# Will this change to a Trainium2 kernel pass its check?

The kernel runs 3 model parts in a row (gemma270, modernb, openelm) on the 8 cores of one Trainium2 chip. It is written with Tile and Bass and kept as a source tree under src/, which a build step joins into one file. The check builds it, runs it in the instruction-level simulator with the race detector on, and compares the outputs with a reference. The source before the change passes.

## The change

~~~diff
--- a/src/common/to_first.py
+++ b/src/common/to_first.py
@@ -15,12 +15,13 @@
         yield rank, arm.logical - rank
 def open_sends(core, outs, sems):
     return core.tc.collective(replica_groups=ALL_CORES, shared_outs=[t[:] for t in outs], sems=sems, stream="first", alternate_barrier_sems=True)
-def to_first(core, whole, place, src, then=None):
+def to_first(core, whole, moves, then=None):
     with open_sends(core, [whole], 1) as cc:
         for rank, first in arms(core):
-            send(cc, first + rank, first, place(rank), src, cc.sems[0])
+            for place, src in moves:
+                send(cc, first + rank, first, place(rank), src, cc.sems[0])
             if rank == 0:
-                total = sum(route(first + r, first)[1].bit_count() for r in range(CORES))
+                total = len(moves) * sum(route(first + r, first)[1].bit_count() for r in range(CORES))
                 cc.wait_inc(cc.sems[0], total, acquire=[whole[:]])
                 if then:
                     then()
--- a/src/gemma270/output.py
+++ b/src/gemma270/output.py
@@ -1,7 +1,7 @@
 from src.common.arena import view
 from src.common.hw import BF16
 from src.common.to_first import to_first
-from src.gemma270.config import DIM_TILES
+from src.gemma270.config import DIM_TILES, GROUPS, TOKENS
 def rows(core, g, banks):
     nc, n = core.nc, g.size // 2
     y, rows = core.tile("g.y" + g.tag), core.tile("g.y_rows" + g.tag)
@@ -12,11 +12,11 @@
         for k in range(DIM_TILES):
             nc.tensor.transpose(ps[0:n, k, :], part[:, k, s, :], core.tile("ident")[:])
         copy(rows[:, s, :], ps[0:n].rearrange("p k f -> p (k f)"))
-def send(core, g):
-    nc, rows = core.nc, core.tile("g.y_rows" + g.tag)
-    whole = nc.dram_tensor("y0" + g.tag, [8 * g.size, 640], BF16)
-    place = whole[:, :].rearrange("(i r s) f -> r i (s f)", r=8, s=2)
-    out = core.outs[0][8 * g.first : 8 * (g.first + g.size), :]
-    store = lambda: nc.gpsimd.dma_start(out=out, in_=whole[:, :])
-    to_first(core, whole, lambda r: place[r], rows[:].rearrange("p s f -> p (s f)"), store)
+def send(core):
+    nc = core.nc
+    whole = nc.dram_tensor("y0", [8 * TOKENS, 640], BF16)
+    def move(g):
+        place = whole[8 * g.first : 8 * (g.first + g.size), :].rearrange("(i r s) f -> r i (s f)", r=8, s=2)
+        return lambda r: place[r], core.tile("g.y_rows" + g.tag)[:].rearrange("p s f -> p (s f)")
+    to_first(core, whole, [move(g) for g in GROUPS], lambda: nc.gpsimd.dma_start(out=core.outs[0][:, :], in_=whole[:, :]))
 
--- a/src/modernb/output.py
+++ b/src/modernb/output.py
@@ -9,5 +9,5 @@
     whole = nc.dram_tensor("y1", [8 * TOKENS, 768], BF16)
     place = whole[:, :].rearrange("(c p) f -> c p f", c=8)
     store = lambda: nc.gpsimd.dma_start(out=core.outs[1][:, :], in_=whole[:, :])
-    to_first(core, whole, lambda r: place[r], rows[:], store)
+    to_first(core, whole, [(lambda r: place[r], rows[:])], store)
 
--- a/src/openelm/ffn.py
+++ b/src/openelm/ffn.py
@@ -25,5 +25,5 @@
     end = feed_forward(core, "o.ffn", steps, ALL_SEQS, RING, hid, ACT.Silu, h, (bank, OUT_BANK))
     core.warm.fill(end[0], 4000)
     nc.vector.tensor_tensor(part[:], acc.rearrange("p o n -> p (o n)"), core.tile("o.x2_own")[:], ALU.add)
-    to_first(core, parts, lambda r: parts[:, r, :], part[:])
+    to_first(core, parts, [(lambda r: parts[:, r, :], part[:])])
 
--- a/src/schedule.py
+++ b/src/schedule.py
@@ -120,8 +120,7 @@
     core.stream.hold(core.tile("m.near_keys"), core.tile("m.near_vals"))
     core.stream.queue([w_q, o_plan.cache(core)[1], w_ox, w_oy])
     with behind(core, arrived(core, core.tile("m.near_keys"), core.tile("m.near_vals"))):
-        for g in (A, B):
-            g_output.send(core, g)
+        g_output.send(core)
     m_attend.attend(core)
     core.stream.release("m.w_o")
     with behind(core, *m_ffn.ffn(core)):
~~~

## Review

The diff turns two collectives of the gemma270 output into one that sends a list of moves and waits for len(moves) times a bit count. The first hunk lies in src/common/to_first.py: how does send route the data, and what does each send add to cc.sems[0]?

~~~text
$ cat -n src/common/to_first.py | sed -n '1,60p'
1	from concourse import mybir
2	from concourse.libnrt import CoreAddress, get_dma_mask_from_physical
3	from concourse.replica_groups import logical_to_physical_core_id
4	from src.common.hw import ALL_CORES, CORES
5	NODE = 128
6	def route(a, b):
7	    here, there = (logical_to_physical_core_id(x) for x in (a, b))
8	    return CoreAddress.from_physical(there), get_dma_mask_from_physical(here, there)
9	def send(cc, a, b, out, src, sem):
10	    to, engines = route(a, b)
11	    cc.remote_dma(out, src, remote_sem=sem, pid=to.pnc, routing_id=to.rid, dma_engine_mask=engines)
12	def arms(core):
13	    for arm in core.tc.SwitchCoreId([mybir.EngineType.Pool], n=NODE):
14	        rank = arm.logical % CORES
15	        yield rank, arm.logical - rank
16	def open_sends(core, outs, sems):
17	    return core.tc.collective(replica_groups=ALL_CORES, shared_outs=[t[:] for t in outs], sems=sems, stream="first", alternate_barrier_sems=True)
18	def to_first(core, whole, place, src, then=None):
19	    with open_sends(core, [whole], 1) as cc:
20	        for rank, first in arms(core):
21	            send(cc, first + rank, first, place(rank), src, cc.sems[0])
22	            if rank == 0:
23	                total = sum(route(first + r, first)[1].bit_count() for r in range(CORES))
24	                cc.wait_inc(cc.sems[0], total, acquire=[whole[:]])
25	                if then:
26	                    then()
27	def from_last(core, whole, spare, src):
28	    with open_sends(core, [whole, spare], 2) as cc:
29	        for rank, first in arms(core):
30	            if rank == CORES - 1:
31	                for s in range(CORES):
32	                    send(cc, first + rank, first + s, whole[:], src(s), cc.sems[0])
33	            send(cc, first + rank, first + rank, spare[:], src(0), cc.sems[1])
34	            for sem, a, tile in ((cc.sems[0], CORES - 1, whole), (cc.sems[1], rank, spare)):
35	                cc.wait_inc(sem, route(first + a, first + rank)[1].bit_count(), acquire=[tile[:]])
36	def to_neighbours(core, moves):
37	    with open_sends(core, [m[0] for m in moves], len(moves)) as cc:
38	        for rank, first in arms(core):
39	            others = [r for r in (rank - 1, rank + 1) if 0 <= r < CORES]
40	            for sem, (_, before, behind, src) in zip(cc.sems, moves):
41	                for r in others:
42	                    send(cc, first + rank, first + r, behind if r < rank else before, src, sem)
43	            total = sum(route(first + r, first + rank)[1].bit_count() for r in others)
44	            for sem, (tile, *_) in zip(cc.sems, moves):
45	                cc.wait_inc(sem, total, acquire=[tile[:]])
~~~

Lines 6-11 route each send by a DMA engine mask from the core pair alone, and line 23 counts mask bits, one sum per tile sent; what one send adds is not shown. The last hunk replaces the loop over A and B in src/schedule.py by one call. What stands before and after it, and are both groups' rows written by then?

~~~text
$ cat -n src/schedule.py | sed -n '74,150p'
74	        last = g_qkv.queries(core, 0, B)
75	    core.stream.release("g0.w_k", "g0.w_v", "g0.w_q")
76	    with behind(core, turned, sent):
77	        g_load.mask(core)
78	    with behind(core, *last, sent):
79	        late_gains(core)
80	        late_tables(core)
81	    second_layer(core, *first_layer(core))
82	def first_layer(core):
83	    stretches.first(core)
84	    _, q = stretches.behind_a(core, 0, Ffn(core, 0, A), g_qkv.tables(core, 1))
85	    ex = g_qkv.exchange(core, 1)
86	    g_qkv.send(core, 1, A, ex)
87	    core.stream.release("g0.w_o")
88	    ffn = Ffn(core, 0, B, guests=lambda pipe: q.guests(pipe, [0]))
89	    core.stream.release(*g_plan.gated_weights(0))
90	    return ffn, ex
91	def second_layer(core, before, ex):
92	    _, q = stretches.behind_b(core, 1, before)
93	    g_qkv.send(core, 1, B, ex)
94	    ex.close()
95	    core.stream.hold(core.tile("g1.keysB"), core.tile("g1.valsB"))
96	    core.stream.release("g1.w_k", "g1.w_v", "g1.w_q")
97	    ffn = Ffn(core, 1, A, guests=lambda pipe: q.guests(pipe, [0, 1]))
98	    stretches.behind_a(core, 1, ffn)
99	    m_qkv.take(core, core.nc.gpsimd)
100	    for name in ("m.q", "o.q", "m.near_keys", "m.near_vals"):
101	        core.nc.gpsimd.memset(core.tile(name)[:], 0.0)
102	    ex = m_qkv.exchange(core)
103	    core.stream.release("g1.w_o")
104	    ffn = Ffn(core, 1, B)
105	    core.stream.release(*g_plan.gated_weights(1))
106	    with behind(core, *stretches.last(core, ffn)):
107	        m_qkv.swap(core, ex)
108	        ex.close()
109	        ffn.add(warm=False)
110	        g_output.rows(core, A, (0, 3))
111	def modernb(core):
112	    w_q, w_k, w_v, w_ox, w_oy, *rest = o_plan.weights(core.ins)
113	    core.stream.hold(core.tile("m.rows_in"))
114	    core.stream.queue([w_k, w_v])
115	    end = m_qkv.front(core)
116	    m_qkv.send(core)
117	    with behind(core, *end):
118	        g_output.rows(core, B, (4, 2))
119	    core.stream.release("m.w_k", "m.w_v", "m.w_q")
120	    core.stream.hold(core.tile("m.near_keys"), core.tile("m.near_vals"))
121	    core.stream.queue([w_q, o_plan.cache(core)[1], w_ox, w_oy])
122	    with behind(core, arrived(core, core.tile("m.near_keys"), core.tile("m.near_vals"))):
123	        for g in (A, B):
124	            g_output.send(core, g)
125	    m_attend.attend(core)
126	    core.stream.release("m.w_o")
127	    with behind(core, *m_ffn.ffn(core)):
128	        m_output.hand_on(core)
129	        core.stream.hold(core.tile("o.rows_in"))
130	        core.stream.queue(rest)
131	        m_output.send(core)
132	        for n in range(5):
133	            o_cache.key_columns(core, n)
134	    core.stream.release("m.w_gate", "m.w_up", "m.w_down", "o.k_past")
135	def openelm(core):
136	    o_qkv.take(core)
137	    o_cache.value_rows(core)
138	    core.stream.release("o.v_past")
139	    values = o_qkv.values(core, o_qkv.qkv(core))
140	    o_qkv.place(core)
141	    for copy in values:
142	        core.nc.scalar.copy(*copy)
143	    o_attend.attend(core)
144	    o_project.project_out(core)
145	    o_ffn.ffn(core)
146	    o_output.finish(core)
147	def run(tc, stack, ins, outs):
148	    arena = Arena(tc, stack, buffers(), STAGES)
149	    scratch = stack.enter_context(tc.sbuf_pool(name="scratch", bufs=2))
150	    core = core_module.Core(tc, ins, outs, arena, scratch)
~~~

Rows of A are made at line 110 and rows of B at line 118, both before the sends at line 124; later lines 129 and 131 hold o.rows_in and send modernb's output. The hunk imports GROUPS and TOKENS from src/gemma270/config.py and slices at 8 * g.first. Does GROUPS cover TOKENS, in what order and sizes, and do both names exist?

~~~text
$ cat -n src/gemma270/config.py | sed -n '1,50p'
1	LAYERS = 2
2	DIM_TILES = 5
3	DIM = 640
4	HEADS = 4
5	HEAD = 256
6	HIDDEN_TILES = 16
7	EPS = 1e-6
8	TOKENS = 160
9	class Group:
10	    def __init__(self, tag, first, size, hidden_step, **banks):
11	        self.tag, self.first, self.size = tag, first, size
12	        self.cols = slice(first, first + size)
13	        self.blocks = size // 32
14	        self.first_block = first // 32
15	        self.key_tiles = size // 16
16	        self.hidden_step = hidden_step
17	        self.out_bank, self.sum_bank, self.query_banks = banks["out"], banks["sums"], banks["queries"]
18	A = Group("A", 0, 64, 4, out=3, sums=3, queries=(6,))
19	B = Group("B", 64, 96, 2, out=2, sums=1, queries=(6, 2))
20	GROUPS = (A, B)
21	HIDDEN_BANKS = (0, 1, 7)
22	KEY_BANK, VALUE_BANK = 4, 5
23	G_A, G_QN, G_KN, G_A2, G_M, G_M2 = 0, 10, 14, 18, 28, 38
24	def gain_row(ins, name, first, count):
25	    return ins[f"gemma270_{name}"].rearrange("l (k p) -> (l k) p", p=128), first, count, 1
26	def early_gains(ins):
27	    return [gain_row(ins, *x) for x in (("g_a", G_A, 10), ("g_kn", G_KN, 4), ("g_qn", G_QN, 4))]
28	def late_gains(ins):
29	    return [gain_row(ins, *x) for x in (("g_a2", G_A2, 10), ("g_m", G_M, 10), ("g_m2", G_M2, 10))]
~~~

The tile g.y_rows with the group's tag is the source of each send, and it may be placed over other tiles. For g.y, GROUPS and y_rows in src: where is that tile placed, and which lines use the names?

~~~text
$ grep -rnE 'y_rows|"g\.y|GROUPS|"m\.near|to_first\b' src
src/modernb/output.py:2:from src.common.to_first import from_last, to_first
src/modernb/output.py:5:    rows = core.tile("m.y_rows")
src/modernb/output.py:8:    nc, rows = core.nc, core.tile("m.y_rows")
src/modernb/output.py:12:    to_first(core, whole, lambda r: place[r], rows[:], store)
src/modernb/plan.py:26:        Buf("m.near_keys", [2, DIM_TILES, n], BF16, "g1.behindA", "m.att"),
src/modernb/plan.py:27:        Buf("m.near_vals", [768], BF16, "g1.behindA", "m.att"),
src/modernb/plan.py:32:        Buf("m.y_rows", [768], BF16, "m.ffn", "end", parts=n),
src/modernb/ffn.py:44:    out, n = core.tile("m.y_rows"), HALF * 128
src/modernb/qkv.py:5:from src.common.to_first import to_neighbours
src/schedule.py:100:    for name in ("m.q", "o.q", "m.near_keys", "m.near_vals"):
src/schedule.py:120:    core.stream.hold(core.tile("m.near_keys"), core.tile("m.near_vals"))
src/schedule.py:122:    with behind(core, arrived(core, core.tile("m.near_keys"), core.tile("m.near_vals"))):
src/common/to_first.py:18:def to_first(core, whole, place, src, then=None):
src/gemma270/config.py:20:GROUPS = (A, B)
src/gemma270/output.py:3:from src.common.to_first import to_first
src/gemma270/output.py:7:    y, rows = core.tile("g.y" + g.tag), core.tile("g.y_rows" + g.tag)
src/gemma270/output.py:16:    nc, rows = core.nc, core.tile("g.y_rows" + g.tag)
src/gemma270/output.py:21:    to_first(core, whole, lambda r: place[r], rows[:].rearrange("p s f -> p (s f)"), store)
src/gemma270/plan.py:4:from src.gemma270.config import A, DIM_TILES, GROUPS, HIDDEN_TILES, LAYERS, TOKENS
src/gemma270/plan.py:19:    for g in GROUPS:
src/gemma270/plan.py:21:        b.append(Buf("g.y" + g.tag, [DIM_TILES, g.size], BF16, "g1.postB", "m.qkv"))
src/gemma270/plan.py:22:        b.append(Buf("g.y_rows" + g.tag, [2, 640], BF16, "g1.postB", "end", parts=g.size // 2))
src/gemma270/plan.py:26:        for k, g in enumerate(GROUPS):
src/gemma270/load.py:4:from src.gemma270.config import GROUPS
src/gemma270/load.py:17:        for g in GROUPS:
src/gemma270/qkv.py:7:from src.gemma270.config import DIM, DIM_TILES, EPS, G_A, G_KN, G_QN, GROUPS, HEAD, KEY_BANK, VALUE_BANK
src/gemma270/qkv.py:20:    return Exchange(core, [core.tile(f"g{i}.{t}{g.tag}") for g in GROUPS for t in ("keys", "vals")], 4)
src/openelm/output.py:7:    parts, y, rows = core.tile("o.parts"), core.tile("o.y"), core.tile("o.y_rows")
src/openelm/plan.py:31:        Buf("o.y_rows", [1536], BF16, "end", "end", parts=ALL_SEQS),
src/openelm/ffn.py:5:from src.common.to_first import to_first
src/openelm/ffn.py:28:    to_first(core, parts, lambda r: parts[:, r, :], part[:])
~~~

GROUPS is A (first 0, size 64) and B (first 64, size 96), which cover TOKENS 160; both y_rows live from g1.postB to end (src/gemma270/plan.py:22). The number of collectives on stream "first" falls by one, so alternating semaphores may change pairing. Where does lib/concourse implement alternate_barrier_sems and the waits?

~~~text
$ grep -rnE 'alternate_barrier_sems|def wait_inc|def remote_dma|def collective\b|class .*Collective' lib/concourse
(library or docs, not printed)
~~~

The grep pointed to lib/concourse/tile.py 603-763 for the collective context and wait_inc, 1108 for remote_dma and 1857-2293 for the alternating sets. From line 603: which semaphores does one context share with the next?

~~~text
$ cat -n lib/concourse/tile.py | sed -n '603,682p'
(library or docs, not printed)
~~~

The same grep pointed to line 727 for wait_inc. Does its body or text demand one exact count, and may several sends on one semaphore from one core come before a single wait?

~~~text
$ cat -n lib/concourse/tile.py | sed -n '727,806p'
(library or docs, not printed)
~~~

The lines read of wait_inc show no bound on the count; its text asks a core to announce a set of arrivals only once it has traced its own sends that belong to that set. Among the users in src, which other collectives, streams and slot counts stand near this one?

~~~text
$ grep -rnE 'collective|open_sends|to_first\(|from_last\(|to_neighbours\(|Exchange\b|stream="|wait_inc|remote_dma|dram_tensor|\barrived\(|num_.*sem' src
src/modernb/output.py:6:    from_last(core, core.tile("o.rows_in"), core.tile("o.rows_spare"), lambda s: rows[40 + 3 * s : 43 + 3 * s, :])
src/modernb/output.py:9:    whole = nc.dram_tensor("y1", [8 * TOKENS, 768], BF16)
src/modernb/output.py:12:    to_first(core, whole, lambda r: place[r], rows[:], store)
src/modernb/qkv.py:1:from src.common.exchange import Exchange
src/modernb/qkv.py:10:    return Exchange(core, [core.tile("m.rows_in")], 1)
src/modernb/qkv.py:157:    to_neighbours(core, [(keys, keys[:, 0], keys[:, 1], k[:]), (vals, low, high, v[:])])
src/schedule.py:122:    with behind(core, arrived(core, core.tile("m.near_keys"), core.tile("m.near_vals"))):
src/common/to_first.py:11:    cc.remote_dma(out, src, remote_sem=sem, pid=to.pnc, routing_id=to.rid, dma_engine_mask=engines)
src/common/to_first.py:16:def open_sends(core, outs, sems):
src/common/to_first.py:17:    return core.tc.collective(replica_groups=ALL_CORES, shared_outs=[t[:] for t in outs], sems=sems, stream="first", alternate_barrier_sems=True)
src/common/to_first.py:18:def to_first(core, whole, place, src, then=None):
src/common/to_first.py:19:    with open_sends(core, [whole], 1) as cc:
src/common/to_first.py:24:                cc.wait_inc(cc.sems[0], total, acquire=[whole[:]])
src/common/to_first.py:27:def from_last(core, whole, spare, src):
src/common/to_first.py:28:    with open_sends(core, [whole, spare], 2) as cc:
src/common/to_first.py:35:                cc.wait_inc(sem, route(first + a, first + rank)[1].bit_count(), acquire=[tile[:]])
src/common/to_first.py:36:def to_neighbours(core, moves):
src/common/to_first.py:37:    with open_sends(core, [m[0] for m in moves], len(moves)) as cc:
src/common/to_first.py:45:                cc.wait_inc(sem, total, acquire=[tile[:]])
src/common/exchange.py:3:def arrived(core, *tiles):
src/common/exchange.py:6:class Exchange:
src/common/exchange.py:9:        self.cc = self.stack.enter_context(core.tc.collective(replica_groups=ALL_CORES, shared_outs=[o[:] for o in outs], sems=sems))
src/common/exchange.py:14:        inc = self.cc.remote_dma_broadcast_einops(dst, src, remote_sem=sem, repeat=pattern, sizes=sizes or None)
src/common/exchange.py:15:        self.cc.wait_inc(sem, inc, acquire=[whole[:]])
src/common/exchange.py:20:        inc = self.cc.remote_dma_broadcast_einops(dst[:], src, remote_sem=sem, rearrange=pattern, sizes=sizes or None)
src/common/exchange.py:21:        self.cc.wait_inc(sem, inc, acquire=[dst[:]])
src/gemma270/output.py:17:    whole = nc.dram_tensor("y0" + g.tag, [8 * g.size, 640], BF16)
src/gemma270/output.py:21:    to_first(core, whole, lambda r: place[r], rows[:].rearrange("p s f -> p (s f)"), store)
src/gemma270/qkv.py:3:from src.common.exchange import Exchange
src/gemma270/qkv.py:20:    return Exchange(core, [core.tile(f"g{i}.{t}{g.tag}") for g in GROUPS for t in ("keys", "vals")], 4)
src/openelm/project.py:3:from src.common.exchange import Exchange
src/openelm/project.py:15:    ex = Exchange(core, [whole], 1)
src/openelm/ffn.py:28:    to_first(core, parts, lambda r: parts[:, r, :], part[:])
~~~

The grep in lib pointed to lib/concourse/tile.py line 1108 for remote_dma. Does remote_dma bound sizes, and how does it order two sends of one collective?

~~~text
$ cat -n lib/concourse/tile.py | sed -n '1108,1180p'
(library or docs, not printed)
~~~

The listing shows stream "first" used through to_first, from_last and to_neighbours, and Exchange collectives without a stream. The lines of remote_dma itself forward one mask and the collective's order token, and check that the destination is declared in shared_outs; they check no size. The earlier grep also pointed to lib/concourse/tile.py 2059 and 2065. How do ring slots advance when one collective fewer is opened?

~~~text
$ cat -n lib/concourse/tile.py | sed -n '2059,2138p'
(library or docs, not printed)
~~~

The wait total for two moves is twice the mask-bit sum at src/common/to_first.py line 23, added to what the slot already counts. Is there in lib/concourse an upper bound on a semaphore value or on a wait, and how many bits does one core pair's mask hold?

~~~text
$ grep -rnE 'def get_dma_mask_from_physical|MAX_SEM|SEM(APHORE)?_MAX|max_sem|ring_slots|COLLECTIVE_SEM|collective_sem.*= |NUM_COLLECTIVE' lib/concourse
(library or docs, not printed)
~~~

Lines 2115-2128 advance the ring by the slots taken, so later collectives sit one slot earlier; lib/concourse/tile_rust.pyi:551 names 8 as a default count. No value bound or mask width was shown. In src/common/exchange.py, reached from the Exchange listing: what does arrived order ahead of the send, and when do Exchange slots get their waits?

~~~text
$ cat -n src/common/exchange.py | sed -n '1,40p'
1	from contextlib import ExitStack
2	from src.common.hw import ALL_CORES
3	def arrived(core, *tiles):
4	    pool = core.nc.gpsimd
5	    return pool.keepalive_nop([pool.lower_ap(t[:]) for t in tiles])
6	class Exchange:
7	    def __init__(self, core, outs, sems):
8	        self.stack = ExitStack()
9	        self.cc = self.stack.enter_context(core.tc.collective(replica_groups=ALL_CORES, shared_outs=[o[:] for o in outs], sems=sems))
10	        self.slot = 0
11	    def gather(self, dst, src, pattern, whole, **sizes):
12	        sem = self.cc.sems[self.slot]
13	        self.slot += 1
14	        inc = self.cc.remote_dma_broadcast_einops(dst, src, remote_sem=sem, repeat=pattern, sizes=sizes or None)
15	        self.cc.wait_inc(sem, inc, acquire=[whole[:]])
16	        return self.cc.last_trigger
17	    def all_to_all(self, dst, src, pattern, **sizes):
18	        sem = self.cc.sems[self.slot]
19	        self.slot += 1
20	        inc = self.cc.remote_dma_broadcast_einops(dst[:], src, remote_sem=sem, rearrange=pattern, sizes=sizes or None)
21	        self.cc.wait_inc(sem, inc, acquire=[dst[:]])
22	    def close(self):
23	        self.stack.close()
~~~

src/common/exchange.py lines 3-5 show a keepalive_nop on gpsimd over the two near tiles, and lines 14-15 and 20-21 trace a wait directly after each send. The value bound, the mask width and the arena's placement at runtime were not read and stay open with low weight.

## Verdict

1. The change sends the rows of A and B in one collective on stream "first" into one DRAM tensor y0, instead of two collectives into y0A and y0B.
2. Count: before, each semaphore waited for one sum of mask bits. Now each core sends twice per arm on one slot, and the wait is twice that sum, traced after both sends, with whole acquired before the store. Both moves use the same mask (to_first.py:6-11), so no partial count releases the store. A value bound was not read; it is open but unlikely to be reached.
3. Addresses: A is first 0, size 64; B is first 64, size 96 (config.py:18-19). Rows 0-511 and 512-1279 of y0 are disjoint and cover 8 * 160 = 1280. The rearrange inside each slice is the old one, and each lambda binds its own place.
4. Sources: rows are traced at schedule.py:110 and 118, before the send. Both y_rows live until "end" (plan.py:22), so the declared lifetime covers the later read.
5. Slots and barrier sets: the ring advances by slots taken (tile.py:2115-2128), so later collectives move by one slot. Each src sender traces its wait beside its sends. The shift likely opens neither a semaphore race nor a deadlock; the schedule itself was not seen.
6. The count weighs most, and it comes out right.

Forecast: passes.

## The check

~~~text
tile_stack_gemma270_modernb_openelm.py: 46 modules, 2443 lines
Relative error of output 0 in the simulator: 5.278e-03
Relative error of output 1 in the simulator: 6.108e-03
Relative error of output 2 in the simulator: 6.662e-03
1 passed
~~~

## What the pass rests on

The check passed, with relative errors 5.278e-03, 6.108e-03 and 6.662e-03, which answers the question but does not show why. The safety rests most on the doubled total for the single slot. What does the check report when the factor len(moves) alone is removed from that total?

In to_first the total len(moves) times the sum of mask bits guards the store of y0 into output 0, which rank 0 issues on gpsimd after wait_inc with acquire=[whole[:]]. All eight cores send two moves on cc.sems[0]. Without the factor the announced count is half of the increments, so increments of either move from any core can meet the wait, and the store can read rows of y0 that have not arrived. The calls of modernb and openelm pass one move and keep their total. The race detector should report a semaphore race or a data race on y0.

~~~diff
--- a/src/common/to_first.py
+++ b/src/common/to_first.py
@@ -21,7 +21,7 @@
             for place, src in moves:
                 send(cc, first + rank, first, place(rank), src, cc.sems[0])
             if rank == 0:
-                total = len(moves) * sum(route(first + r, first)[1].bit_count() for r in range(CORES))
+                total = sum(route(first + r, first)[1].bit_count() for r in range(CORES))
                 cc.wait_inc(cc.sems[0], total, acquire=[whole[:]])
                 if then:
                     then()
~~~

The build should succeed and the run should fail in the race detector, most likely with SemaphoreRace on the slot of the y0 collective, since different increments can meet the halved wait; a RaceCondition on y0 is the second possibility.

~~~text
tile_stack_gemma270_modernb_openelm.py: 46 modules, 2443 lines
E   concourse.bass_interp.WorkerRaceCondition: Worker process crashed during simulation: 1 (exit code 1)
E   Worker 1 raised bass_rust.SemaphoreRace: Pool (I-4275) waits for semaphore $115 collective_3_88 >= 112, which can be met by core 1 (I-4276) (incremented it to 32), core 1 (I-4277) (incremented it to 48), core 0 (I-4272) (incremented it to 64), core 0 (I-4273) (incremented it to 80), core 4 (I-4268) (incremented it to 88), core 4 (I-4269) (incremented it to 96), core 5 (I-4270) (incremented it to 104), core 7 (I-4266) (incremented it to 112) and also by core 0 (I-4273) (incremented it to 80), core 4 (I-4268) (incremented it to 88), core 4 (I-4269) (incremented it to 96), core 5 (I-4270) (incremented it to 104), core 7 (I-4266) (incremented it to 112), core 5 (I-4271) (incremented it to 120), core 3 (I-4280) (incremented it to 136), core 7 (I-4267) (incremented it to 144), core 3 (I-4281) (incremented it to 160), core 6 (I-4264) (incremented it to 168): on hardware the wait may pass after either.
1 failed
~~~

## Why

In src/common/to_first.py each core now sends both moves of the gemma270 output on cc.sems[0], and rank 0 announces len(moves) times the sum of mask bits, with whole acquired before the store into output 0. With that total the check passed. With the factor alone removed, worker 1 raised SemaphoreRace: Pool waited for collective_3_88 >= 112, a value that different sets of increments could meet, one list naming none of core 1's. This bears out the count. The runs do not isolate the disjoint row ranges of y0, the lifetimes of g.y_rowsA and g.y_rowsB, or the shift of the ring slots. In these runs, the sends to rank 0 held where the announced total covered every send on its semaphore, and failed where it covered half of them.

Read before the verdict: src/common/to_first.py:1-60, src/schedule.py:74-150, src/gemma270/config.py:1-50, lib/concourse/tile.py:603-682, lib/concourse/tile.py:727-806, lib/concourse/tile.py:1108-1180, lib/concourse/tile.py:2059-2138, src/common/exchange.py:1-40.
